# Will this change to a Trainium2 kernel pass its check?

The kernel runs 3 model parts in a row (vith, stable3, phimoe) on the 8 cores of one Trainium2 chip. It is written with Tile and Bass and kept as a source tree under src/, which a build step joins into one file. The check builds it, runs it in the instruction-level simulator with the race detector on, and compares the outputs with a reference. The source before the change passes.

## The change

~~~diff
--- a/src/common/attention.py
+++ b/src/common/attention.py
@@ -8,11 +8,10 @@
     heads: int
     scale: float
     causal: bool
-def prepare(k, qk, v, heads):
-    nc = k.nc
-    nc.gpsimd.memset(qk[64:128, :, :], 0.0)
-    nc.gpsimd.memset(qk[TOP : TOP + 1, heads:, :], 1.0)
-    nc.gpsimd.memset(v[:, :, :, E : E + 1], 1.0)
+def prepare(engine, qk, v, heads):
+    engine.memset(qk[64:128, :, :], 0.0)
+    engine.memset(qk[TOP : TOP + 1, heads:, :], 1.0)
+    engine.memset(v[:, :, :, E : E + 1], 1.0)
 def keys_of(c, tile):
     return (tile + 1) * 128 if c.causal else c.tokens
 def maxima(k, c, b, qk):
--- a/src/phimoe/plan.py
+++ b/src/phimoe/plan.py
@@ -2,7 +2,7 @@
 BUFS = [
     ("p.w_gate", c.CHUNKS * 2 * c.F * 2, "v.attn", "p.up", 1),
     ("p.w_up", c.CHUNKS * 2 * c.F * 2, "v.mlp0", "p.up", 1),
-    ("p.w_down", c.KD * c.D * 2, "s.two", "p.up", 1),
+    ("p.w_down", c.KD * c.D * 2, "p.up", "p.up", 1),
     ("p.cols16", 2 * c.CHUNKS * 2, "start", "v.qkv", 1),
     ("p.cols", 2 * c.CHUNKS * 4, "start", "p.up", 1),
     ("p.gates16", 4 * 2, "start", "p.up", 1),
--- a/src/phimoe/sparse.py
+++ b/src/phimoe/sparse.py
@@ -6,28 +6,33 @@
 TILES += [(1, q, slice(0, 128), slice(128 * q - 448, 128 * q - 320)) for q in range(4, 7)]
 def scaled(k, out, ps, m):
     gain, bias = k["p.cols"][:, 0, m : m + 1], k["p.cols"][:, 1, m : m + 1]
-    if m % 3 == 2:
+    if m % 9 in (1, 3, 5, 7):
         k.nc.scalar.activation(out, ps, ACT.Identity, bias=bias, scale=gain)
     else:
         k.nc.vector.tensor_scalar(out, ps, gain, bias, op0=ALU.mult, op1=ALU.add)
-def picked(k):
+def picked(k, out):
     h, take = k["p.h"][:].rearrange("p j (q m) -> p j m q", m=c.CHUNKS), k["p.take"]
-    out = k.sb("p.picked", [128, c.CHUNKS, N])
     for q in range(0, c.CHUNKS, 4):
-        ps = k.ps("mid", [128, 4, N])
+        ps = k.ps("wide", [128, 4, N])
         for m in range(q, q + 4):
             for j in range(2):
                 k.nc.tensor.matmul(ps[:, m - q, :], lhsT=h[:, j, m, :], rhs=take[:, j, :], start=j == 0, stop=j == 1)
         for m in range(q, q + 4):
             scaled(k, out[:, m, :], ps[:, m - q, :], m)
-    return out
-def hidden(k, x):
+        yield range(q, q + 4)
+def hidden(k):
     nc = k.nc
+    x = k.sb("p.picked", [128, c.CHUNKS, N])
     both = [k.ps("mid", [128, c.KD, c.SLOTS]) for _ in range(2)]
-    for ps, w in zip(both, (k["p.w_gate"], k["p.w_up"])):
-        for e, q, part, cols in TILES:
-            for m in range(c.CHUNKS):
-                nc.tensor.matmul(ps[part, q, :], lhsT=w[:, e, m, cols], rhs=x[:, m, e * c.SLOTS : (e + 1) * c.SLOTS], start=m == 0, stop=m == c.CHUNKS - 1)
+    ahead = picked(k, x)
+    chunks = next(ahead)
+    while chunks is not None:
+        more = next(ahead, None)
+        for m in chunks:
+            for ps, w in zip(both, (k["p.w_gate"], k["p.w_up"])):
+                for i, (e, q, part, cols) in enumerate(TILES):
+                    nc.tensor.matmul(ps[part, q, :], lhsT=w[:, e, m, cols], rhs=x[:, m, e * c.SLOTS : (e + 1) * c.SLOTS], start=m == 0 and i == 0, stop=m == c.CHUNKS - 1, skip_group_check=True)
+        chunks = more
     silu, hid = k.sb("p.silu", [128, c.KD, c.SLOTS], F32), k.sb("p.hidden", [128, c.KD, c.SLOTS])
     nc.scalar.activation(silu[:], both[0][:], ACT.Silu)
     nc.vector.tensor_tensor(hid[:], both[1][:], silu[:], op=ALU.mult)
@@ -54,5 +59,5 @@
             nc.tensor.matmul(ps[:].rearrange("p s f -> p (s f)"), lhsT=give[:, j, :], rhs=rows[:, q * 512 : (q + 1) * 512], start=True, stop=True)
             (nc.scalar.copy if q % 2 else nc.vector.tensor_copy)(part[:, 2 * q : 2 * q + 2, j, :], ps[:])
 def run(k):
-    spread(k, down(k, hidden(k, picked(k))))
+    spread(k, down(k, hidden(k)))
 
--- a/src/schedule.py
+++ b/src/schedule.py
@@ -1,3 +1,4 @@
+from src.common.ctx import ACT
 from src.common.order import chain, run, take, weave
 from src.common.vectors import Vectors
 from src.phimoe import dense as p_dense
@@ -54,7 +55,7 @@
         if t < 6:
             v_qkv.project(k, t)
         if t:
-            v_qkv.add_bias(k, t - 1)
+            v_qkv.collect(k, t - 1)
         if t < 4:
             v_ln.normed(k, t + 2)
             v_ln.turned(k, t + 2)
@@ -62,6 +63,8 @@
             v_qkv.turn(k, t - 1)
         if t < 3:
             v_ln.statistics(k, t + 3)
+        if t == 3:
+            k.nc.scalar.preload_act_table(ACT.Exp)
     s_load.angles(k)
     p_load.vectors(k)
 def vith_attention(k):
@@ -71,6 +74,7 @@
     run(take(top, 2))
     k.vectors.turn()
     run(top)
+    v_fold.up(k)
     bias = s_fold.bias(k)
     weave(v_attn.weights(k, 1), v_attn.maxima(k, 2))
     run(take(bias, 1), v_attn.mix(k, 1))
@@ -78,10 +82,9 @@
     run(take(bias, 2), v_attn.mix(k, 2))
     v_ln.residual(k)
     weave(v_attn.weights(k, 0), take(bias, 6))
-    run(v_attn.mix(k, 0), p_select.prepare(k))
+    run(v_attn.mix(k, 0))
     return bias
 def vith_out(k, bias):
-    v_fold.up(k)
     run(v_out.project(k, 1))
     second = v_out.project(k, 2)
     run(take(second, 1))
@@ -89,8 +92,9 @@
     last = v_out.project(k, 0)
     run(take(last, 1))
     weave(last, v_out.normed(k, 2), take(bias, 5))
-    weave(v_out.normed(k, 0), (bias, 2), v_fold.up_gains(k))
+    weave(v_out.normed(k, 0), (bias, 2), (v_fold.up_gains(k), 2), p_select.prepare(k))
 def vith_mlp(k):
+    k.nc.scalar.preload_act_table(ACT.Gelu_apprx_tanh)
     s_fold.begin(k)
     fold = s_fold.chunks(k)
     weave((chain(v_mlp.up(k, 1), v_mlp.down(k, 1)), 2), take(fold, 5))
@@ -110,9 +114,10 @@
 def stable3_projections(k, up):
     s_qkv.begin(k)
     weave(s_qkv.run(k, 0), take(up, 5))
+    k.nc.scalar.preload_act_table(ACT.Exp)
     second = s_qkv.run(k, 1)
-    weave(s_attn.maxima(k, 0), take(second, 2), take(up, 3))
-    weave(s_attn.weights(k, 0), take(second, 2))
+    weave(s_attn.maxima(k, 0), take(second, 5), take(up, 3))
+    weave(s_attn.weights(k, 0), take(second, 3))
     run(s_attn.mix(k, 0), up)
     weave(second, v_finish.rows(k, 1), v_finish.rows(k, 2))
     run(v_finish.total(k, 0))
@@ -121,16 +126,14 @@
     k.sb("s.y", [128, 4, 320])
     for b in range(2):
         s_load.residual(k, b)
-    down = k.stream.pieces(*p_load.down(k))
-    weave(s_attn.maxima(k, 1), take(down, 5))
-    weave(s_attn.weights(k, 1), take(down, 5))
-    run(s_attn.mix(k, 1))
-    weave(s_out.run(k, 0), down)
+    run(s_attn.maxima(k, 1), s_attn.weights(k, 1), s_attn.mix(k, 1))
+    run(s_out.run(k, 0))
     p_norm.send(k)
     run(v_finish.rows(k, 0), s_out.run(k, 1))
-    v_finish.store(k)
     p_norm.run(k)
     p_norm.residual(k)
+    k.stream.load(*p_load.down(k))
+    v_finish.store(k)
     s_out.store(k)
 def phimoe(k):
     k.sb("p.part", [128, 8, 2, 256])
--- a/src/stable3/qkv.py
+++ b/src/stable3/qkv.py
@@ -3,7 +3,7 @@
 from src.stable3 import config as c
 from src.stable3 import ln
 def begin(k):
-    attention.prepare(k, k.sb("s.qk", [128, 2 * c.HEADS, c.TOKENS]), k.sb("s.val", [128, 4, c.HEADS, attention.V]), c.HEADS)
+    attention.prepare(k.nc.gpsimd, k.sb("s.qk", [128, 2 * c.HEADS, c.TOKENS]), k.sb("s.val", [128, 4, c.HEADS, attention.V]), c.HEADS)
 def turn(k, t, src, bias, rows):
     nc = k.nc
     cs, n = k["s.cs"], c.ROT
@@ -30,7 +30,8 @@
         for i in range(2):
             for m in range(c.CHUNKS):
                 k.pe = nc.tensor.matmul(ps[:, i, 0:480], lhsT=h[:, m, j * 128 : (j + 1) * 128], rhs=w[:, m, i, :], start=m == 0, stop=m == c.CHUNKS - 1)
-            yield
+                if m % 4 == 3:
+                    yield
         rows = k.sb("s.rows", [128, 2, c.HEADS, c.E])
         src = slots(ps[:])
         turn(k, t, src[:, :, 0 : c.HEADS], bias[:, :, 0 : c.HEADS], rows)
--- a/src/vith/fold.py
+++ b/src/vith/fold.py
@@ -8,11 +8,11 @@
         k.nc.vector.tensor_scalar_mul(folded[:, :, m, :], w[:, :, m, :], gain[:, m : m + 1])
 def biases(k):
     nc, w = k.nc, k["v.w_qkv"]
-    ps = k.ps("mid", [128, 3, c.WIDTH])
-    nc.tensor.matmul(ps[:], lhsT=k.consts.ones, rhs=k["v.b_row"][:], start=True, stop=False)
+    ps = k.ps("mid", [1, 3, c.WIDTH])
+    nc.tensor.matmul(ps[:], lhsT=k.consts.ones[:, 0:1], rhs=k["v.b_row"][:], start=True, stop=False)
     for m in range(c.CHUNKS):
-        nc.tensor.matmul(ps[:], lhsT=k["v.ga16"][:, 1, m : m + 1].to_broadcast([128, 128]), rhs=w[:, :, m, :], start=False, stop=m == c.CHUNKS - 1)
-    nc.scalar.copy(k.sb("v.bias", [128, 3, c.WIDTH], F32)[:], ps[:])
+        nc.tensor.matmul(ps[:], lhsT=k["v.ga16"][:, 1, m : m + 1], rhs=w[:, :, m, :], start=False, stop=m == c.CHUNKS - 1)
+    nc.scalar.copy(k.sb("v.bias", [1, 3, c.WIDTH])[:], ps[:])
 def up(k):
     nc, w = k.nc, k["v.w_up"]
     ps = k.ps("small", [128, c.HT])
--- a/src/vith/plan.py
+++ b/src/vith/plan.py
@@ -7,7 +7,7 @@
     ("v.w_down", c.HT * c.D * 2, "start", "v.mlp0", 1),
     ("v.w_fold", 3 * CH * c.WIDTH * 2, "start", "v.qkv", 1),
     ("v.b_row", 3 * c.WIDTH * 2, "start", "v.qkv", 1),
-    ("v.bias", 3 * c.WIDTH * 4, "start", "v.qkv", 1),
+    ("v.bias", 3 * c.WIDTH * 2, "start", "v.qkv", 1),
     ("v.ga16", 2 * CH * 2, "start", "v.qkv", 1),
     ("v.gain", CH * 4, "start", "v.qkv", 1),
     ("v.bup", c.HT * 4, "start", "v.mlp0", 1),
--- a/src/vith/qkv.py
+++ b/src/vith/qkv.py
@@ -3,14 +3,15 @@
 from src.vith import config as c
 def begin(k):
     rows = k.sb("v.rows", [128, 6, 3, c.HEADS, attention.V])
-    attention.prepare(k, k.sb("v.qk", [128, 2 * c.HEADS, c.TOKENS]), rows[:, :, 2], c.HEADS)
+    attention.prepare(k.nc.vector, k.sb("v.qk", [128, 2 * c.HEADS, c.TOKENS]), rows[:, :, 2], c.HEADS)
 def project(k, t):
     nc, w = k.nc, k["v.w_fold"]
     ps = k.t[f"v.ps{t}"] = k.ps("mid", [128, 3, c.HEADS, c.E])
     for m in range(c.CHUNKS):
-        nc.tensor.matmul(ps[:], lhsT=k[f"v.h1{t}"][:, m, :], rhs=w[:, :, m, :], start=m == 0, stop=m == c.CHUNKS - 1)
-def add_bias(k, t):
-    k.nc.vector.tensor_tensor(k["v.rows"][:, t, :, :, 0 : c.E], k[f"v.ps{t}"][:], k["v.bias"][:].rearrange("p s (h e) -> p s h e", e=c.E), op=ALU.add)
+        nc.tensor.matmul(ps[:], lhsT=k[f"v.h1{t}"][:, m, :], rhs=w[:, :, m, :], start=m == 0, stop=False)
+    nc.tensor.matmul(ps[:], lhsT=k.consts.ones, rhs=k["v.bias"][:], start=False, stop=True)
+def collect(k, t):
+    k.nc.scalar.copy(k["v.rows"][:, t, :, :, 0 : c.E], k[f"v.ps{t}"][:])
 def turn(k, t):
     tr = k.ps("mid", [128, 2, c.HEADS, 128], BF)
     for s in range(2):
~~~

## Review

The diff rewrites src/schedule.py in many places: v_fold.up, p_select.prepare and the load of p.w_down move. What is the order of stages there up to line 99, and which calls stand around v_fold.up and p_select.prepare?

~~~text
$ cat -n src/schedule.py | sed -n '20,99p'
20	from src.vith import load as v_load
21	from src.vith import mlp as v_mlp
22	from src.vith import out as v_out
23	from src.vith import qkv as v_qkv
24	STAGES = ["start", "v.qkv", "v.attn", "v.out", "v.mlp", "v.mlp0", "s.one", "s.two", "p.up", "p.down", "end"]
25	def buffers(k):
26	    dram = lambda name, *shape: k.nc.dram_tensor(name, list(shape), k["dtype"])
27	    k.t["y0"] = [dram("y0", 3, 256, vc.D)] + [dram(f"y0_columns{b}", 256, 320) for b in (1, 2)]
28	    k.t["y1"] = dram("y1", 4, 128, 2560)
29	def vith_front(k):
30	    v_load.first_vectors(k)
31	    for t in range(2):
32	        v_load.tile(k, t)
33	    v_load.projections(k)
34	    for t in range(2, 6):
35	        v_load.tile(k, t)
36	    k.vectors = Vectors(k)
37	    v_qkv.begin(k)
38	    k.consts.rest(k)
39	    k.index("gpsimd")
40	    v_load.own_tokens(k)
41	    v_load.out_weights(k)
42	    s_load.weights(k)
43	    v_load.mlp_weights(k)
44	    v_ln.statistics(k, 0)
45	    v_ln.normed(k, 0)
46	    v_ln.turned(k, 0)
47	    v_ln.statistics(k, 1)
48	    v_fold.gains(k)
49	    v_ln.normed(k, 1)
50	    v_fold.biases(k)
51	    v_ln.turned(k, 1)
52	    v_ln.statistics(k, 2)
53	    for t in range(7):
54	        if t < 6:
55	            v_qkv.project(k, t)
56	        if t:
57	            v_qkv.add_bias(k, t - 1)
58	        if t < 4:
59	            v_ln.normed(k, t + 2)
60	            v_ln.turned(k, t + 2)
61	        if t:
62	            v_qkv.turn(k, t - 1)
63	        if t < 3:
64	            v_ln.statistics(k, t + 3)
65	    s_load.angles(k)
66	    p_load.vectors(k)
67	def vith_attention(k):
68	    s_load.out_weights(k)
69	    k.stream.load(*p_load.inner(k, "gate"))
70	    top = v_attn.maxima(k, 1)
71	    run(take(top, 2))
72	    k.vectors.turn()
73	    run(top)
74	    bias = s_fold.bias(k)
75	    weave(v_attn.weights(k, 1), v_attn.maxima(k, 2))
76	    run(take(bias, 1), v_attn.mix(k, 1))
77	    weave(v_attn.weights(k, 2), v_attn.maxima(k, 0))
78	    run(take(bias, 2), v_attn.mix(k, 2))
79	    v_ln.residual(k)
80	    weave(v_attn.weights(k, 0), take(bias, 6))
81	    run(v_attn.mix(k, 0), p_select.prepare(k))
82	    return bias
83	def vith_out(k, bias):
84	    v_fold.up(k)
85	    run(v_out.project(k, 1))
86	    second = v_out.project(k, 2)
87	    run(take(second, 1))
88	    weave(second, v_out.normed(k, 1))
89	    last = v_out.project(k, 0)
90	    run(take(last, 1))
91	    weave(last, v_out.normed(k, 2), take(bias, 5))
92	    weave(v_out.normed(k, 0), (bias, 2), v_fold.up_gains(k))
93	def vith_mlp(k):
94	    s_fold.begin(k)
95	    fold = s_fold.chunks(k)
96	    weave((chain(v_mlp.up(k, 1), v_mlp.down(k, 1)), 2), take(fold, 5))
97	    p_select.count(k)
98	    weave((v_mlp.up(k, 2), 2), take(fold, 2))
99	    down = v_mlp.down(k, 2)
~~~

The lines showed the front, attention and out stages: v_fold.up stood first in vith_out at line 84, p_select.prepare stood in run at line 81, and p_select.count follows at line 97. From the later diff hunks of src/schedule.py: what stands around the late load of p.w_down, and in what order do the phimoe stages follow?

~~~text
$ cat -n src/schedule.py | sed -n '99,170p'
99	    down = v_mlp.down(k, 2)
100	    weave(take(down, 2), take(fold, 1))
101	    run(v_finish.total(k, 1))
102	    weave(down, s_ln.own(k, 0), take(fold, 2))
103	    up = k.stream.pieces(*p_load.inner(k, "up"))
104	    weave(v_mlp.up(k, 0), take(up, 3))
105	    down = v_mlp.down(k, 0)
106	    weave(take(down, 3), take(up, 2))
107	    run(v_finish.total(k, 2))
108	    weave(down, s_ln.own(k, 1), take(up, 1))
109	    return up
110	def stable3_projections(k, up):
111	    s_qkv.begin(k)
112	    weave(s_qkv.run(k, 0), take(up, 5))
113	    second = s_qkv.run(k, 1)
114	    weave(s_attn.maxima(k, 0), take(second, 2), take(up, 3))
115	    weave(s_attn.weights(k, 0), take(second, 2))
116	    run(s_attn.mix(k, 0), up)
117	    weave(second, v_finish.rows(k, 1), v_finish.rows(k, 2))
118	    run(v_finish.total(k, 0))
119	def stable3_output(k):
120	    k.sb("s.res", [128, 4, 320])
121	    k.sb("s.y", [128, 4, 320])
122	    for b in range(2):
123	        s_load.residual(k, b)
124	    down = k.stream.pieces(*p_load.down(k))
125	    weave(s_attn.maxima(k, 1), take(down, 5))
126	    weave(s_attn.weights(k, 1), take(down, 5))
127	    run(s_attn.mix(k, 1))
128	    weave(s_out.run(k, 0), down)
129	    p_norm.send(k)
130	    run(v_finish.rows(k, 0), s_out.run(k, 1))
131	    v_finish.store(k)
132	    p_norm.run(k)
133	    p_norm.residual(k)
134	    s_out.store(k)
135	def phimoe(k):
136	    k.sb("p.part", [128, 8, 2, 256])
137	    with k.tc.If(p_select.crowded(k)) as crowded:
138	        p_dense.run(k)
139	    with crowded.Else():
140	        p_sparse.run(k)
141	    p_finish.send(k)
142	    p_finish.total(k)
143	def run_all(k):
144	    buffers(k)
145	    vith_front(k)
146	    vith_out(k, vith_attention(k))
147	    up = vith_mlp(k)
148	    stable3_projections(k, up)
149	    stable3_output(k)
150	    phimoe(k)
~~~

The lines showed that p.w_down was loaded before p_norm.send and now comes after p_norm.residual, and that phimoe branches at line 137. The sparse hunk now starts only the first matmul of a bank with start and fills x through a generator. What are TILES, the PSUM tiles and the users of p.w_down there?

~~~text
$ cat -n src/phimoe/sparse.py | sed -n '1,58p'
1	from src.common.ctx import ACT, ALU, F32
2	from src.phimoe import config as c
3	from src.phimoe.select import N
4	TILES = [(0, q, slice(0, 128), slice(128 * q, 128 * q + 128)) for q in range(3)]
5	TILES += [(0, 3, slice(0, 64), slice(384, 448)), (1, 3, slice(64, 128), slice(0, 64))]
6	TILES += [(1, q, slice(0, 128), slice(128 * q - 448, 128 * q - 320)) for q in range(4, 7)]
7	def scaled(k, out, ps, m):
8	    gain, bias = k["p.cols"][:, 0, m : m + 1], k["p.cols"][:, 1, m : m + 1]
9	    if m % 3 == 2:
10	        k.nc.scalar.activation(out, ps, ACT.Identity, bias=bias, scale=gain)
11	    else:
12	        k.nc.vector.tensor_scalar(out, ps, gain, bias, op0=ALU.mult, op1=ALU.add)
13	def picked(k):
14	    h, take = k["p.h"][:].rearrange("p j (q m) -> p j m q", m=c.CHUNKS), k["p.take"]
15	    out = k.sb("p.picked", [128, c.CHUNKS, N])
16	    for q in range(0, c.CHUNKS, 4):
17	        ps = k.ps("mid", [128, 4, N])
18	        for m in range(q, q + 4):
19	            for j in range(2):
20	                k.nc.tensor.matmul(ps[:, m - q, :], lhsT=h[:, j, m, :], rhs=take[:, j, :], start=j == 0, stop=j == 1)
21	        for m in range(q, q + 4):
22	            scaled(k, out[:, m, :], ps[:, m - q, :], m)
23	    return out
24	def hidden(k, x):
25	    nc = k.nc
26	    both = [k.ps("mid", [128, c.KD, c.SLOTS]) for _ in range(2)]
27	    for ps, w in zip(both, (k["p.w_gate"], k["p.w_up"])):
28	        for e, q, part, cols in TILES:
29	            for m in range(c.CHUNKS):
30	                nc.tensor.matmul(ps[part, q, :], lhsT=w[:, e, m, cols], rhs=x[:, m, e * c.SLOTS : (e + 1) * c.SLOTS], start=m == 0, stop=m == c.CHUNKS - 1)
31	    silu, hid = k.sb("p.silu", [128, c.KD, c.SLOTS], F32), k.sb("p.hidden", [128, c.KD, c.SLOTS])
32	    nc.scalar.activation(silu[:], both[0][:], ACT.Silu)
33	    nc.vector.tensor_tensor(hid[:], both[1][:], silu[:], op=ALU.mult)
34	    return hid
35	def down(k, hid):
36	    nc, w = k.nc, k["p.w_down"]
37	    out = k.sb("p.rows", [128, c.D])
38	    for q in range(0, c.D, 1024):
39	        ps = k.ps("wide", [128, 2, 512])
40	        for i in range(2):
41	            cols = slice(q + 512 * i, q + 512 * i + 512)
42	            for s in range(4):
43	                for e in range(2):
44	                    _, block, part, _ = TILES[4 * e + s]
45	                    nc.tensor.matmul(ps[64 * e : 64 * e + 64, i, :], lhsT=hid[part, block, :], rhs=w[part, block, cols], start=s == 0, stop=s == 3)
46	            (nc.scalar.copy if i else nc.vector.tensor_copy)(out[:, cols], ps[:, i, :])
47	    return out
48	def spread(k, rows):
49	    nc = k.nc
50	    part, give = k["p.part"], k["p.give"]
51	    for j in range(2):
52	        for q in range(4):
53	            ps = k.ps("mid", [128, 2, c.OWN])
54	            nc.tensor.matmul(ps[:].rearrange("p s f -> p (s f)"), lhsT=give[:, j, :], rhs=rows[:, q * 512 : (q + 1) * 512], start=True, stop=True)
55	            (nc.scalar.copy if q % 2 else nc.vector.tensor_copy)(part[:, 2 * q : 2 * q + 2, j, :], ps[:])
56	def run(k):
57	    spread(k, down(k, hidden(k, picked(k))))
~~~

The read of src/phimoe/sparse.py showed TILES at lines 4 to 6. The diff also moves p_select.prepare from line 81 to line 92 of src/schedule.py. Which lines of src/ define the select functions, the weave and stream calls and the PSUM tile allocator?

~~~text
$ grep -rnE 'def (prepare|count|crowded|weave|take|run|chain|pieces|load|ps|sb|index|up_gains|up|bias|send|residual|normed)\(|preload_act_table|p\.w_down|v\.bias|w_down' src
src/main.py:16:        "vith_w_q": col, "vith_w_k": col, "vith_w_v": col, "vith_w_up": col, "vith_w_down": row,
src/main.py:19:        "phimoe_w_gate": (ALL, None, None), "phimoe_w_up": (ALL, None, None), "phimoe_w_down": (ALL, None, None),
src/stable3/fold.py:18:def bias(k):
src/stable3/load.py:23:def residual(k, b):
src/stable3/qkv.py:21:def run(k, b):
src/stable3/out.py:3:def run(k, b):
src/common/ctx.py:16:    def index(self, engine):
src/common/ctx.py:27:    def sb(self, name, shape, dtype=BF):
src/common/ctx.py:30:    def ps(self, tag, shape, dtype=F32):
src/common/arena.py:45:    def sb(self, name, shape, dtype=BF):
src/common/arena.py:52:    def ps(self, tag, shape, dtype):
src/common/stream.py:6:    def load(self, name, shape, parts):
src/common/stream.py:9:    def pieces(self, name, shape, parts, paced=True):
src/common/order.py:1:def run(*stages):
src/common/order.py:5:def weave(*stages):
src/common/order.py:13:def chain(*stages):
src/common/order.py:16:def take(stage, steps):
src/common/attention.py:11:def prepare(k, qk, v, heads):
src/vith/mlp.py:3:def up(k, b):
src/vith/mlp.py:16:    hid, w = k[f"v.hid{b}"], k["v.w_down"]
src/vith/plan.py:7:    ("v.w_down", c.HT * c.D * 2, "start", "v.mlp0", 1),
src/vith/plan.py:10:    ("v.bias", 3 * c.WIDTH * 4, "start", "v.qkv", 1),
src/vith/ln_in.py:4:def residual(k):
src/vith/ln_in.py:12:def normed(k, t):
src/vith/fold.py:15:    nc.scalar.copy(k.sb("v.bias", [128, 3, c.WIDTH], F32)[:], ps[:])
src/vith/fold.py:16:def up(k):
src/vith/fold.py:23:def up_gains(k):
src/vith/load.py:29:    k.stream.load("v.w_down", [128, c.HT, c.D], lambda t: [(t[:], rows(k.dram("vith_w_down")))])
src/vith/qkv.py:13:    k.nc.vector.tensor_tensor(k["v.rows"][:, t, :, :, 0 : c.E], k[f"v.ps{t}"][:], k["v.bias"][:].rearrange("p s (h e) -> p s h e", e=c.E), op=ALU.add)
src/vith/out.py:23:def normed(k, b):
src/phimoe/sparse.py:36:    nc, w = k.nc, k["p.w_down"]
src/phimoe/sparse.py:56:def run(k):
src/phimoe/norm_in.py:6:def send(k):
src/phimoe/norm_in.py:16:def run(k):
src/phimoe/norm_in.py:34:def residual(k):
src/phimoe/plan.py:5:    ("p.w_down", c.KD * c.D * 2, "s.two", "p.up", 1),
src/phimoe/select.py:4:def prepare(k):
src/phimoe/select.py:34:def count(k):
src/phimoe/select.py:36:def crowded(k):
src/phimoe/dense.py:15:def up(k, j):
(46 lines in all)
~~~

The printed lines showed both tiles of hidden and that of picked taken from mid, and that of down from wide at line 39; src/phimoe/select.py holds prepare at line 4 and count at line 34. Which engine work and tiles does select.prepare have, and what do count and crowded need from it now that it moves to line 92 of src/schedule.py?

~~~text
$ cat -n src/phimoe/select.py | sed -n '1,70p'
1	from src.common.ctx import ALU, AX, BF, F32, I32
2	from src.phimoe import config as c
3	N = c.EXPERTS * c.SLOTS
4	def prepare(k):
5	    nc = k.nc
6	    gates, flat = k["p.gates"], k["p.gates"][:].rearrange("p j x -> p (j x)")
7	    mask, mask16 = k.sb("p.mask", [128, 2, c.EXPERTS], F32), k.sb("p.mask16", [128, 2, c.EXPERTS])
8	    nc.vector.tensor_scalar(mask[:].rearrange("p j x -> p (j x)"), flat, 0.0, None, op0=ALU.not_equal)
9	    nc.vector.tensor_copy(mask16[:], mask[:])
10	    ps = k.ps("small", [128, 3, c.EXPERTS])
11	    for j in range(2):
12	        nc.tensor.matmul(ps[:, j, :], lhsT=k.consts.upper[:], rhs=mask16[:, j, :], start=True, stop=j == 0)
13	        if j:
14	            nc.tensor.matmul(ps[:, j, :], lhsT=k.consts.ones_sq[:], rhs=mask16[:, 0, :], start=False, stop=True)
15	    for j in range(2):
16	        nc.tensor.matmul(ps[:, 2, :], lhsT=k.consts.ones_sq[:], rhs=mask16[:, j, :], start=j == 0, stop=j == 1)
17	    yield
18	    pos = k.sb("p.pos", [128, 3, c.EXPERTS], F32)
19	    nc.vector.tensor_copy(pos[:], ps[:])
20	    most = k.sb("p.most", [1, 1], F32)
21	    nc.vector.tensor_reduce(most[:], pos[0:1, 2, :], axis=AX.X, op=ALU.max)
22	    nc.vector.tensor_copy(k.sb("p.count", [1, 1], I32)[:], most[:])
23	    take, give = k.sb("p.take", [128, 2, N]), k.sb("p.give16", [128, 2, N])
24	    for j in range(2):
25	        for x in range(c.EXPERTS):
26	            at = slice(x * c.SLOTS, (x + 1) * c.SLOTS)
27	            for out, scale in ((take, mask), (give, gates)):
28	                nc.vector.tensor_scalar(out[:, j, at], k.consts.count[:, 0 : c.SLOTS], pos[:, j, x : x + 1], scale[:, j, x : x + 1], op0=ALU.is_equal, op1=ALU.mult)
29	    yield
30	    tr = k.ps("mid", [128, 2, 128], BF)
31	    for j in range(2):
32	        nc.tensor.transpose(tr[:, j, :], give[:, j, :], k.consts.eye[:])
33	    nc.vector.tensor_copy(k.sb("p.give", [128, 2, 128])[:], tr[:])
34	def count(k):
35	    k.t["p.tokens"] = k.nc.values_load(k["p.count"][0:1, 0:1], min_val=0, max_val=c.TOKENS)
36	def crowded(k):
37	    return k["p.tokens"] > c.SLOTS
~~~

The read of src/phimoe/select.py showed prepare at lines 4 to 33. The grep placed the allocator behind sb and ps at src/common/arena.py:45 and 52. How are the SBUF buffers of plan.py placed, and when are they freed?

~~~text
$ cat -n src/common/arena.py | sed -n '1,80p'
1	from concourse import mybir
2	from src.common.ctx import BF
3	CAPACITY = 212800
4	BANK = 2048
5	def fit(when, bufs, key):
6	    placed, out = [], {}
7	    for name, size, first, last, copies in sorted(bufs, key=lambda b: (key(b), b[0])):
8	        size = -(-size // 32) * 32 * copies
9	        a, b = when[first], when[last]
10	        assert a <= b, name
11	        at = 0
12	        for lo, hi in sorted((o, o + s) for o, s, x, y in placed if x <= b and a <= y):
13	            if at + size <= lo:
14	                break
15	            at = max(at, hi)
16	        placed.append((at, size, a, b))
17	        out[name] = at
18	    return out, max(o + s for o, s, _, _ in placed)
19	def solve(stages, bufs):
20	    when = {s: i for i, s in enumerate(stages)}
21	    span = lambda b: when[b[3]] - when[b[2]] + 1
22	    size = lambda b: b[1] * b[4]
23	    weigh = lambda seed: lambda b: -size(b) * span(b) ** 0.5 * (1.0 + (seed * 0.061 * (len(b[0]) * 7 + b[1] % 13) % 1.0) * (seed > 0))
24	    for key in (lambda b: -size(b), lambda b: (-span(b), -size(b)), lambda b: -span(b) * size(b), *(weigh(seed) for seed in range(60))):
25	        out, top = fit(when, bufs, key)
26	        if top <= CAPACITY:
27	            return out
28	    most = max((sum(-(-b[1] // 32) * 32 * b[4] for b in bufs if when[b[2]] <= i <= when[b[3]]), s) for s, i in when.items())
29	    raise ValueError(f"the plan needs {top} bytes of {CAPACITY}; the fullest stage holds {most}")
30	class Arena:
31	    def __init__(self, tc, stages, bufs, banks):
32	        names = [b[0] for b in bufs]
33	        assert len(set(names)) == len(names), "a buffer is planned twice"
34	        self.spec = {b[0]: b for b in bufs}
35	        self.offset = solve(stages, bufs)
36	        self.banks = banks
37	        self.sb_cm = tc.tile_pool(name="arena", bufs=1)
38	        self.ps_cm = tc.psum_pool(name="banks", bufs=1)
39	    def __enter__(self):
40	        self.sbuf, self.psum = self.sb_cm.__enter__(), self.ps_cm.__enter__()
41	        return self
42	    def __exit__(self, *exc):
43	        self.ps_cm.__exit__(*exc)
44	        self.sb_cm.__exit__(*exc)
45	    def sb(self, name, shape, dtype=BF):
46	        _, size, _, _, copies = self.spec[name]
47	        need = mybir.dt.size(dtype)
48	        for n in shape[1:]:
49	            need *= n
50	        assert need <= size, f"{name}: {need} bytes, planned {size}"
51	        return self.sbuf.tile(shape, dtype, name=name, tag=name, bufs=copies, offset=self.offset[name])
52	    def ps(self, tag, shape, dtype):
53	        first, copies, banks = self.banks[tag]
54	        pad = [shape[0], banks * BANK // mybir.dt.size(dtype)]
55	        return self.psum.tile(shape, dtype, name=tag, tag=tag, bufs=copies, offset=first * BANK, padded_shape=pad if len(shape) == 2 else None)
~~~

Select.prepare turned out as three parts with small and mid PSUM tiles, taking p.mask, p.mask16, p.pos, p.most, p.count, p.take, p.give16 and p.give; arena.py places the SBUF buffers by the planned stages. The hazards are p.w_down placed from p.up but loaded before v_finish.store and s_out.store, the PSUM start shared by TILES, and the banks held by mid and wide. Which planned buffers, stages and sizes stand in src/phimoe/plan.py?

~~~text
$ grep -rnE '^ +\(".*", .*"[a-z0-9.]+", "[a-z0-9.]+", [0-9a-zA-Z.]+\)|BANKS|"(mid|wide|small)": ?\(' src/phimoe/plan.py
3:    ("p.w_gate", c.CHUNKS * 2 * c.F * 2, "v.attn", "p.up", 1),
4:    ("p.w_up", c.CHUNKS * 2 * c.F * 2, "v.mlp0", "p.up", 1),
5:    ("p.w_down", c.KD * c.D * 2, "s.two", "p.up", 1),
6:    ("p.cols16", 2 * c.CHUNKS * 2, "start", "v.qkv", 1),
7:    ("p.cols", 2 * c.CHUNKS * 4, "start", "p.up", 1),
8:    ("p.gates16", 4 * 2, "start", "p.up", 1),
9:    ("p.gates", 4 * 4, "start", "p.up", 1),
10:    ("p.raw", 2 * 8 * c.IN * 2, "s.one", "p.up", 1),
11:    ("p.st", 2 * 5 * 6 * 4, "s.two", "p.up", 1),
12:    ("p.sts", 8 * 2 * 5 * 6 * 4, "s.one", "p.up", 1),
13:    ("p.stj", 2 * 32 * 6 * 4, "s.two", "p.up", 1),
14:    ("p.mv", 4 * 4, "s.two", "p.up", 1),
15:    ("p.var", 2 * 4, "s.two", "p.up", 1),
16:    ("p.shift", 2 * 4, "s.two", "p.up", 1),
17:    ("p.rstd", 2 * 4, "s.two", "p.up", 1),
18:    ("p.res", 2 * c.OWN * 2, "s.two", "p.down", 1),
19:    ("p.ln.t", 2 * 4, "s.two", "p.up", 1),
20:    ("p.mask", 4 * 4, "start", "p.up", 1),
21:    ("p.mask16", 4 * 2, "start", "p.up", 1),
22:    ("p.pos", 6 * 4, "start", "p.up", 1),
23:    ("p.most", 4, "start", "p.up", 1),
24:    ("p.count", 4, "start", "p.up", 1),
25:    ("p.take", 2 * 128 * 2, "start", "p.up", 1),
26:    ("p.give16", 2 * 128 * 2, "start", "p.up", 1),
27:    ("p.give", 2 * 128 * 2, "start", "p.up", 1),
28:    ("p.h", 2 * c.D * 2, "s.two", "p.up", 1),
29:    ("p.picked", c.CHUNKS * 128 * 2, "p.up", "p.up", 1),
30:    ("p.silu", 448 * 4, "p.up", "p.up", 1),
31:    ("p.hidden", 448 * 2, "p.up", "p.up", 1),
32:    ("p.rows", c.D * 2, "p.up", "p.up", 1),
33:    ("p.turned", c.CHUNKS * 128 * 2, "p.up", "p.up", 1),
34:    ("p.silud", c.F * 4, "p.up", "p.up", 2),
35:    ("p.hid", 2 * c.F * 2, "p.up", "p.up", 2),
36:    ("p.hidt", c.KD * 128 * 2, "p.up", "p.up", 2),
37:    ("p.part", 2 * c.D * 2, "p.up", "p.down", 1),
38:    ("p.parts", 8 * 2 * c.OWN * 2, "s.two", "p.down", 1),
39:    ("p.y", 2 * c.OWN * 2, "p.down", "p.down", 1),
40:    ("p.out", 2 * c.D * 2, "p.down", "p.down", 1),
~~~

The grep of src/phimoe/plan.py listed the planned stages of the p tiles. The arena takes the stages, buffers and banks as arguments, and the root of the build is src/main.py. Where are banks and stages set?

~~~text
$ cat -n src/main.py | sed -n '1,60p'
1	from src import schedule
2	from src.common.arena import Arena
3	from src.common import consts, vectors
4	from src.common.ctx import BF, Ctx
5	from src.common.exchange import Exchange
6	from src.common.stream import Stream
7	from src.phimoe import plan as p_plan
8	from src.stable3 import plan as s_plan
9	from src.vith import plan as v_plan
10	ALL = ("core_a", "core_b", "hbm")
11	BANKS = {"wide": (0, 2, 2), "mid": (4, 3, 1), "small": (7, 1, 1)}
12	BUFS = consts.BUFS + vectors.BUFS + v_plan.BUFS + s_plan.BUFS + p_plan.BUFS
13	def input_shard_spec():
14	    col, row = (None, ALL), (ALL, None)
15	    return {
16	        "vith_w_q": col, "vith_w_k": col, "vith_w_v": col, "vith_w_up": col, "vith_w_down": row,
17	        "vith_b_q": (ALL,), "vith_b_k": (ALL,), "vith_b_v": (ALL,), "vith_b_up": (ALL,),
18	        "stable3_w_q": col, "stable3_w_k": col, "stable3_w_v": col, "stable3_w_o": col,
19	        "phimoe_w_gate": (ALL, None, None), "phimoe_w_up": (ALL, None, None), "phimoe_w_down": (ALL, None, None),
20	        "phimoe_gates": col,
21	    }
22	def tile_stack_vith_stable3_phimoe_kernel(tc, ins, outs):
23	    k = Ctx(tc, ins, outs)
24	    k.t["dtype"] = BF
25	    with Arena(tc, schedule.STAGES, BUFS, BANKS) as k.arena:
26	        k.consts, k.exchange, k.stream = consts.Consts(k), Exchange(k), Stream(k)
27	        with tc.manual_schedule():
28	            schedule.run_all(k)
~~~

The lines showed the small tag as one slot at bank 7, mid as three slots from bank 4, wide as two of two banks, and p.w_down's old span beginning at s.two. Select.prepare holds small over its yield at line 17, now woven with s_fold.bias and v_fold.up_gains. Which lines of src/ take small?

~~~text
$ grep -rnE '\.ps\("small"|fold\.py:|^def bias|^def up_gains|^def up\(|^def weave|^def take|"s\.two", [0-9]|"end", "s\.two"|"s\.(res|y|ysum|out)"|next\(' src
src/stable3/plan.py:5:    ("s.w_o", c.KO * c.OWN * 2, "v.attn", "s.two", 1),
src/stable3/plan.py:9:    ("s.cs16", 2 * 4 * c.ROT * 2, "start", "s.two", 1),
src/stable3/plan.py:10:    ("s.cs", 2 * 4 * 2 * c.ROT * 4, "start", "s.two", 1),
src/stable3/plan.py:23:    ("s.qk", 2 * c.HEADS * c.TOKENS * 2, "s.one", "s.two", 1),
src/stable3/plan.py:24:    ("s.val", 4 * c.HEADS * 96 * 2, "s.one", "s.two", 1),
src/stable3/plan.py:25:    ("s.nm", 2 * c.HEADS * 2, "s.one", "s.two", 2),
src/stable3/plan.py:26:    ("s.p", c.HEADS * 4 * 256 * 2, "s.one", "s.two", 1),
src/stable3/plan.py:27:    ("s.rec", 4 * 4, "s.one", "s.two", 2),
src/stable3/plan.py:28:    ("s.mix", 2 * c.WIDTH * 2, "s.one", "s.two", 2),
src/stable3/plan.py:29:    ("s.mown", 640 * 2, "s.one", "s.two", 2),
src/stable3/plan.py:30:    ("s.mt0", 8 * 640 * 2, "v.mlp0", "s.two", 1),
src/stable3/plan.py:31:    ("s.pairs", 8 * 128 * 2, "s.two", "s.two", 1),
src/stable3/plan.py:32:    ("s.mt1", 8 * 640 * 2, "s.one", "s.two", 1),
src/stable3/plan.py:33:    ("s.res", 4 * c.OWN * 2, "s.two", "s.two", 1),
src/stable3/plan.py:34:    ("s.y", 4 * c.OWN * 2, "s.two", "p.up", 1),
src/stable3/fold.py:18:def bias(k):
src/stable3/load.py:25:    k.nc.sync.dma_start(out=k["s.res"][:, 2 * b : 2 * b + 2, :], in_=k["y0"][b + 1][:, :].rearrange("(j p) n -> p j n", p=128))
src/stable3/out.py:5:    y, mt, w = k["s.y"], k[f"s.mt{b}"], k["s.w_o"]
src/stable3/out.py:19:        nc.vector.tensor_tensor(y[:, 2 * b + j, :], ps[:], k["s.res"][:, 2 * b + j, :], op=ALU.add)
src/stable3/out.py:23:    k.exchange.to_first("y1", all_, lambda r: [(place(r), k["s.y"][:])])
src/schedule.py:120:    k.sb("s.res", [128, 4, 320])
src/schedule.py:121:    k.sb("s.y", [128, 4, 320])
src/common/norm.py:37:    ps = k.ps("small", [128, 2, n])
src/common/order.py:5:def weave(*stages):
src/common/order.py:10:                if next(stage[0], live) is live:
src/common/order.py:16:def take(stage, steps):
src/common/order.py:18:        if next(stage, take) is take:
src/common/vectors.py:16:        ps = k.ps("small", [128, N], BF)
src/common/attention.py:36:        row = k.ps("small", [128, 2, 2, 128])
src/common/attention.py:65:        av = k.ps("small", [128, 2, 2, 128])
src/vith/mlp.py:3:def up(k, b):
src/vith/plan.py:39:    ("v.y16", CH * 32 * 2, "v.mlp", "s.two", 3),
src/vith/plan.py:41:    ("v.twice", 2 * c.D * 2, "s.one", "s.two", 1),
src/vith/fold.py:9:def biases(k):
src/vith/fold.py:16:def up(k):
src/vith/fold.py:18:    ps = k.ps("small", [128, c.HT])
src/vith/fold.py:23:def up_gains(k):
src/phimoe/norm_in.py:7:    y = k["s.y"][:, 0:2, :]
src/phimoe/select.py:10:    ps = k.ps("small", [128, 3, c.EXPERTS])
src/phimoe/dense.py:15:def up(k, j):
~~~

The grep showed small taken at src/common/norm.py:37, src/vith/fold.py:18 and src/phimoe/select.py:10 among six places, and v.y16 and v.twice planned until s.two. One small slot exists and select.prepare holds it over a yield. Where does the norm of common/norm.py take and read small, and does it yield between those lines?

~~~text
$ cat -n src/common/norm.py | sed -n '1,60p'
1	from src.common.ctx import ACT, ALU, AX, F32, I32
2	GUESS, STEP1, STEP2 = 0x5F1FFFF9, 0.703952253, 0.703952253 * 2.38924456
3	def inverse_root(k, tag, out, v):
4	    nc = k.nc
5	    t = k.sb(f"{tag}.t", list(out.shape), F32)
6	    bits = out.bitcast(I32)
7	    nc.vector.tensor_scalar(bits, v.bitcast(I32), 1, None, op0=ALU.logical_shift_right)
8	    nc.vector.tensor_scalar(bits, bits, -1, GUESS, op0=ALU.mult, op1=ALU.add)
9	    for square, rest in ((-STEP1, STEP2), (-0.5, 1.5), (-0.5, 1.5)):
10	        nc.vector.scalar_tensor_tensor(t[:], out, square, out, op0=ALU.mult, op1=ALU.mult)
11	        nc.vector.tensor_tensor(t[:], t[:], v, op=ALU.mult)
12	        nc.vector.scalar_tensor_tensor(out, t[:], rest, out, op0=ALU.add, op1=ALU.mult)
13	def row_statistics(k, tag, x, eps, groups):
14	    nc = k.nc
15	    n = x.shape[0]
16	    st = k.sb(f"{tag}.st", [n, groups, 6], F32)
17	    view = x.rearrange("p (g f) -> p g f", g=groups)
18	    for g in range(groups):
19	        nc.vector.bn_stats(st[:, g, :], view[:, g, :])
20	    mv, std = k.sb(f"{tag}.mv", [n, 2], F32), k.sb(f"{tag}.std", [n, 1], F32)
21	    nc.vector.bn_aggr(mv[:], st[:])
22	    nc.vector.tensor_scalar_add(std[:], mv[:, 1:2], eps)
23	    nc.scalar.activation(std[:], std[:], ACT.Sqrt)
24	    return mv, std
25	def rows(k, out, x, mv, std):
26	    k.nc.vector.reciprocal(std[:], std[:])
27	    k.nc.vector.tensor_scalar(out, x, mv[:, 0:1], std[:], op0=ALU.subtract, op1=ALU.mult)
28	def columns(k, tag, out, x, eps, width):
29	    nc = k.nc
30	    _, m, n = x.shape
31	    both = k.sb(f"{tag}.both", [128, 2, n], F32)
32	    sq = k.sb(f"{tag}.sq", [128, m, n], F32)
33	    nc.scalar.activation(sq[:], x, ACT.Square)
34	    nc.vector.tensor_reduce(both[:, 0, :], x.rearrange("p m n -> p n m"), axis=AX.X, op=ALU.add)
35	    nc.vector.tensor_reduce(both[:, 1, :], sq[:].rearrange("p m n -> p n m"), axis=AX.X, op=ALU.add)
36	    yield
37	    ps = k.ps("small", [128, 2, n])
38	    nc.tensor.matmul(ps[:], lhsT=k.consts.ones32[:], rhs=both[:], start=True, stop=True)
39	    mean, var = k.sb(f"{tag}.mean", [128, 2, n], F32), k.sb(f"{tag}.var", [128, n], F32)
40	    nc.vector.tensor_scalar_mul(mean[:], ps[:], 1.0 / width)
41	    nc.vector.tensor_tensor(var[:], mean[:, 0, :], mean[:, 0, :], op=ALU.mult)
42	    nc.vector.tensor_tensor(var[:], mean[:, 1, :], var[:], op=ALU.subtract)
43	    nc.vector.tensor_scalar(var[:], var[:], 0.0, eps, op0=ALU.max, op1=ALU.add)
44	    yield
45	    rstd = k.sb(f"{tag}.rstd", [128, n], F32)
46	    inverse_root(k, tag, rstd[:], var[:])
47	    yield
48	    wide = lambda v: v.unsqueeze(1).to_broadcast([128, m, n])
49	    nc.vector.tensor_tensor(sq[:], x, wide(mean[:, 0, :]), op=ALU.subtract)
50	    nc.vector.tensor_tensor(out, sq[:], wide(rstd[:]), op=ALU.mult)
~~~

Columns in common/norm.py yields at line 36, takes small at line 37 and reads it on nc.vector at line 40; select.prepare holds small from line 10 to the copy at line 19, over line 17. In src/vith/out.py normed starts at line 23: how many yields come before columns line 37 in the weave of the diff?

~~~text
$ cat -n src/vith/out.py | sed -n '1,50p'
1	from src.common import norm
2	from src.common.ctx import ALU, BF, F32
3	from src.vith import config as c
4	def project(k, b):
5	    nc = k.nc
6	    k.exchange.wait(f"v.mixr{b}", nc.tensor)
7	    got = k[f"v.mixr{b}"][:].rearrange("t r f -> t (r f)")
8	    tr = k.ps("mid", [128, c.CHUNKS, 32], BF)
9	    for m in range(c.CHUNKS):
10	        nc.tensor.transpose(tr[:, m, :], got[:, m * 128 : (m + 1) * 128], k.consts.eye[0:32, 0:32])
11	    mixt = k.sb("v.mixt", [128, c.CHUNKS, 32])
12	    nc.vector.tensor_copy(mixt[:], tr[:])
13	    yield
14	    w = k["v.w_o"]
15	    y = k.ps("mid", [128, c.CHUNKS, 32])
16	    for m in range(c.CHUNKS):
17	        for i in range(c.CHUNKS):
18	            nc.tensor.matmul(y[:, m, :], lhsT=w[:, i, m * 128 : (m + 1) * 128], rhs=mixt[:, i, :], start=i == 0, stop=i == c.CHUNKS - 1)
19	        if m % 2:
20	            yield
21	    k.t[f"v.x2{b}"] = x2 = k.sb("v.x2", [128, c.CHUNKS, 32], F32)
22	    nc.vector.tensor_tensor(x2[:], y[:], k["v.xb"][:, :, 32 * b : 32 * b + 32], op=ALU.add)
23	def normed(k, b):
24	    x2 = k[f"v.x2{b}"]
25	    own = k.sb("v.h2own", [128, c.CHUNKS, 32])
26	    yield from norm.columns(k, "v.lm", own[:], x2[:], c.EPS, c.D)
27	    h2 = k.sb(f"v.h2{b}", [128, 8, c.CHUNKS, 32])
28	    k.exchange.gather(f"v.h2{b}", h2[:].rearrange("p r m t -> p r (m t)"), own[:].rearrange("p m t -> p (m t)"), "R p f -> S p R f")
29	    x2b = k.sb(f"v.x2b{b}", [128, c.CHUNKS, 32], F32)
30	    k.nc.vector.tensor_tensor(x2b[:], x2[:], k.vectors.full("vith_b_down").unsqueeze(2).to_broadcast([128, c.CHUNKS, 32]), op=ALU.add)
31	    yield
~~~

In src/vith/out.py line 26 enters norm.columns with no yield before it, so its first stop is line 36 and its second step takes small at line 37. The diff puts p_select.prepare last in the weave at line 92. Does weave in src/common/order.py, lines 5 to 12, step its stages in turn, and what does a weight of 2 do?

~~~text
$ cat -n src/common/order.py | sed -n '1,30p'
1	def run(*stages):
2	    for stage in stages:
3	        for _ in stage:
4	            pass
5	def weave(*stages):
6	    live = [s if isinstance(s, tuple) else (s, 1) for s in stages]
7	    while live:
8	        for stage in list(live):
9	            for _ in range(stage[1]):
10	                if next(stage[0], live) is live:
11	                    live.remove(stage)
12	                    break
13	def chain(*stages):
14	    for stage in stages:
15	        yield from stage
16	def take(stage, steps):
17	    for _ in range(steps):
18	        if next(stage, take) is take:
19	            return
20	        yield
~~~

Order.py lines 8 to 12 step the stages in list order, a weight of 2 giving two steps a round. So normed takes small at norm.py:37 in round two, before select.prepare reaches its copy at select.py:19. Open: the PSUM start flags, the v.bias rounding, and v_finish.store after the p.w_down load. Does the check stop on this cycle?

## Verdict

1. The change moves p_select.prepare from run (schedule.py:81), where nothing else steps between its parts, into the weave at line 92 behind v_out.normed(k, 0).
2. small is one slot, bank 7 (main.py:11; arena.py:53-55). select.py:10 takes it, lines 12-16 write it, line 17 yields, and line 19 reads it on nc.vector. The old run drained this before any other user took small.
3. weave (order.py:8-12) steps in list order. Round one: normed enters norm.columns (out.py:26) and stops at norm.py:36; prepare, last in the list, takes small and stops at select.py:17.
4. Round two: normed goes first, takes small at norm.py:37, issues its matmul at line 38 and reads it on nc.vector at line 40. The slot is likely freed only by the copy at select.py:19, which is issued later in that round.
5. The copy stands on nc.vector behind norm.py:40, which waits for the matmul of line 38, which waits for the slot that the copy frees. That is a cycle, and manual_schedule (main.py:27) likely keeps the issued order.
6. Open, weighed lower: p.w_down, planned from p.up, may share bytes with v.twice or v.y16 (until s.two); the single start flag in hidden; bf16 v.bias; the table preloads. The cycle comes earlier and weighs most.

Forecast: deadlock.

## The check

~~~text
tile_stack_vith_stable3_phimoe.py: 37 modules, 1284 lines
E   concourse.bass_interp.DeadlockException: Deadlock detected!
E   Tile small_1330 (needed by I-1331, InstMatmult from src/common/norm.py:38) is waiting for a slot of tag 'small' (without tag= or offset=, a tile's tag is its name) of pool 'banks' (bufs=1); all of that tag's slots are held by small_1324.
E   If the tiles on a line above must be live at the same time, raise bufs= for their tag or give some of them another tag.
E   If tiles on the same bytes must be live at the same time, give one of them other bytes, for example with offset= or a larger ring window.
Core 0 deadlocked waiting for tile slot small_1330 (space=PSUM, bytes=262144, tag=Some("small_banks_98")) in I-1331
(cores stuck: [0]; every core's waits and its program are in check.log)
1 failed
~~~

## Finding the cause

The check did stop on the cycle: small_1330, needed at src/common/norm.py:38, waits for a slot held by small_1324. The holder is likely the tile of select.py:10. Which lines of check.log name small_1324, its instructions, and the copy behind norm.py:40?

~~~text
$ grep -rnE 'small_13(24|30)|select\.py:(1[0-9]|2[0-9]|3[0-9])|norm\.py:(3[6-9]|4[0-9])' check.log
2:Core 0, ins I-1334, InstTensorScalarPtr from src/common/norm.py:40 deadlocked waiting for instruction I-1331, InstMatmult from src/common/norm.py:38 to complete in instruction I-1334
3:Core 0, ins I-1335, InstTensorTensor from src/common/norm.py:41 deadlocked waiting for instruction I-1334, InstTensorScalarPtr from src/common/norm.py:40 to complete in instruction I-1335
4:Core 0, ins I-1336, InstTensorTensor from src/common/norm.py:42 deadlocked waiting for instruction I-1335, InstTensorTensor from src/common/norm.py:41 to complete in instruction I-1336
5:Core 0, ins I-1336, InstTensorTensor from src/common/norm.py:42 deadlocked waiting for instruction I-1334, InstTensorScalarPtr from src/common/norm.py:40 to complete in instruction I-1336
6:Core 0, ins I-1337, InstTensorScalarPtr from src/common/norm.py:43 deadlocked waiting for instruction I-1336, InstTensorTensor from src/common/norm.py:42 to complete in instruction I-1337
7:Core 0, ins I-1338, InstMatmult from src/stable3/fold.py:26 deadlocked waiting for instruction I-1331, InstMatmult from src/common/norm.py:38 to start in instruction I-1338
15:Core 0, ins I-1346, InstTensorScalarPtr from src/vith/fold.py:25 deadlocked waiting for instruction I-1337, InstTensorScalarPtr from src/common/norm.py:43 to start in instruction I-1346
17:Core 0, ins I-1349, InstTensorCopy from src/phimoe/select.py:19 deadlocked waiting for instruction I-1347, InstTensorScalarPtr from src/vith/fold.py:25 to start in instruction I-1349
18:Core 0, ins I-1351, InstTensorReduce from src/phimoe/select.py:21 deadlocked waiting for instruction I-1349, InstTensorCopy from src/phimoe/select.py:19 to complete in instruction I-1351
19:Core 0, ins I-1353, InstTensorCopy from src/phimoe/select.py:22 deadlocked waiting for instruction I-1351, InstTensorReduce from src/phimoe/select.py:21 to complete in instruction I-1353
20:Core 0, ins I-1356, InstTensorScalarPtr from src/phimoe/select.py:28 deadlocked waiting for instruction I-1349, InstTensorCopy from src/phimoe/select.py:19 to complete in instruction I-1356
21:Core 0, ins I-1356, InstTensorScalarPtr from src/phimoe/select.py:28 deadlocked waiting for instruction I-1353, InstTensorCopy from src/phimoe/select.py:22 to start in instruction I-1356
22:Core 0, ins I-1357, InstTensorScalarPtr from src/phimoe/select.py:28 deadlocked waiting for instruction I-1349, InstTensorCopy from src/phimoe/select.py:19 to complete in instruction I-1357
23:Core 0, ins I-1357, InstTensorScalarPtr from src/phimoe/select.py:28 deadlocked waiting for instruction I-1356, InstTensorScalarPtr from src/phimoe/select.py:28 to start in instruction I-1357
24:Core 0, ins I-1358, InstTensorScalarPtr from src/phimoe/select.py:28 deadlocked waiting for instruction I-1349, InstTensorCopy from src/phimoe/select.py:19 to complete in instruction I-1358
[cut]
~~~

The matched lines of check.log showed the chain: norm.py:40 waits for norm.py:38, src/vith/fold.py:25 waits behind norm.py:43, and select.py:19 waits behind fold.py:25. The matmul of norm.py:38 is on nc.tensor, the other instructions named here, except the matmul of src/stable3/fold.py:26, on nc.vector. They did not print the site of small_1324, which is likely select.py:10. Is stepping p_select.prepare before normed in the weave enough for the kernel to pass?

The message names small_1330, needed by the matmul of src/common/norm.py:38, with the one slot of small held by small_1324, likely the tile of src/phimoe/select.py:10. The change moved p_select.prepare from a run that steps one stage at a time to the end of the last weave of vith_out. In round one normed stops at norm.py:36 and prepare then takes small and stops at select.py:17. In round two normed takes small first, at norm.py:37. The freeing copy, select.py:19, is issued later on nc.vector, behind norm.py:40 to 43 and src/vith/fold.py:25, and norm.py:40 waits for the matmul that waits for the slot. With prepare first in the weave, its copy is issued in round two before normed takes small, so the wait points only backwards.

~~~diff
--- a/src/schedule.py
+++ b/src/schedule.py
@@ -92,7 +92,7 @@
     last = v_out.project(k, 0)
     run(take(last, 1))
     weave(last, v_out.normed(k, 2), take(bias, 5))
-    weave(v_out.normed(k, 0), (bias, 2), (v_fold.up_gains(k), 2), p_select.prepare(k))
+    weave(p_select.prepare(k), v_out.normed(k, 0), (bias, 2), (v_fold.up_gains(k), 2))
 def vith_mlp(k):
     k.nc.scalar.preload_act_table(ACT.Gelu_apprx_tanh)
     s_fold.begin(k)
~~~

The build should get past norm.py:38, since the copy of select.py:19 now precedes the taking of small by normed. The kernel likely passes; what stays open is the v_finish.store after the load of p.w_down and the single start flag in hidden.

~~~text
tile_stack_vith_stable3_phimoe.py: 37 modules, 1284 lines
Relative error of output 0 in the simulator: 3.503e-03
Relative error of output 1 in the simulator: 4.906e-03
Relative error of output 2 in the simulator: 5.947e-03
1 passed
~~~

## Why

The change moved p_select.prepare into the last weave of vith_out, behind v_out.normed(k, 0). The tag small has one slot. Prepare takes it at src/phimoe/select.py:10 and yields at line 17, before the copy at line 19; in the next round normed takes small first, at src/common/norm.py:37. In check.log norm.py:40 waits for the matmul of norm.py:38, and the copy waits behind src/vith/fold.py:25. The build stopped with small_1330 waiting for small_1324; the printed lines do not name the latter's site, but the code points to select.py:10. Moving prepare to the front of that weave was the only edit, and the check passed. With the copy issued after normed(k, 0) took small, the build deadlocked; with it issued before, as in the source before the change and the last version, the check passed.

Read before the verdict: src/schedule.py:20-99, src/schedule.py:99-170, src/phimoe/sparse.py:1-58, src/phimoe/select.py:1-70, src/common/arena.py:1-80, src/main.py:1-60, src/common/norm.py:1-60, src/vith/out.py:1-50, src/common/order.py:1-30.
